# Will this change to a Trainium2 kernel pass its check?

The kernel runs 3 model parts in a row (tinyllama, hgrn, minicpm2) on the 8 cores of one Trainium2 chip. It is written with Tile and Bass and kept as a source tree under src/, which a build step joins into one file. The check builds it, runs it in the instruction-level simulator with the race detector on, and compares the outputs with a reference. The source before the change passes.

## The change

~~~diff
--- a/src/schedule.py
+++ b/src/schedule.py
@@ -39,10 +39,10 @@
     inputs.load_angles(cx)
     inputs.load(cx)
     cx.stream.feed("wo1")
-    cx.stream.feed("wgu1", count=8)
+    cx.stream.feed("wgu1", count=10)
     inputs.load_own(cx)
     vectors.load(cx)
-    cx.stream.feed("wgu1", count=p1.EARLY - 8)
+    cx.stream.feed("wgu1")
     cx.exchange = Exchange(cx, [[(name, EXCHANGES[name]) for name in group] for group in GROUPS])
 def tinyllama(cx):
     qkv1.run(cx)
@@ -50,14 +50,14 @@
     attention.run(cx, {1: lambda: attention.send(cx, A), 2: lambda: attention.send(cx, B)})
     vectors.turn(cx)
     gates.prepare(cx)
-    p1.join_ends(cx, 0, p1.EARLY)
+    p1.join_ends(cx)
     first, second = project1.run(cx, A, 0), project1.run(cx, B, 1)
     some(first, 1)
     some(second, 1)
     go(first, second)
     up, scale = mlp1.up_by_rows(cx, A), mlp1.row(cx, A)
     cx.stream.hold(some(up, 1))
-    cx.stream.feed("wgu1", "wd1", "wg2", "wp2", "wgu2", "k_past")
+    cx.stream.feed("wd1", "wg2", "wp2", "wgu2", "k_past")
     some(up, 6)
     some(scale, 1)
     some(up, 3)
--- a/src/tinyllama/mlp.py
+++ b/src/tinyllama/mlp.py
@@ -1,7 +1,6 @@
 from src.common import glu, matmul, norm, pipeline
 from src.common.ctx import ALU, BF16, F32
 from src.tinyllama.config import D, KT
-from src.tinyllama.plan import EARLY, join_ends
 W = "wgu1"
 def _tiles(i):
     return [(0, 640)] if i == 5 else [(0, i * 128), (1, 768 + i * 128)]
@@ -21,8 +20,6 @@
     hid = _hidden(cx, chunk)
     banks = [cx.bank([128, 2, n], F32, (i,)) for i in range(6)]
     for k in range(KT):
-        if k == EARLY - 4:
-            join_ends(cx, EARLY, KT)
         rhs = x[:, k // 2, (k % 2) * n : (k % 2) * n + n]
         for i in range(6):
             tiles = _tiles(i)
--- a/src/tinyllama/plan.py
+++ b/src/tinyllama/plan.py
@@ -35,9 +35,8 @@
     Load("wgu1", "in", "upB", by_ktiles(KT, 2 * HIDDEN + 64, 1, lambda ins: [(0, ins["tinyllama_w_gate"]), (HIDDEN + 64, ins["tinyllama_w_up"])])),
     Load("wd1", "in", "downB", _down + [([128, 1, 2048], _down_last, _pad)]),
 ]
-EARLY = 12
-def join_ends(cx, first, end):
-    for t in cx.stream.arrived["wgu1"][first:end]:
+def join_ends(cx):
+    for t in cx.stream.arrived["wgu1"]:
         cx.nc.scalar.copy(t[:, :, HIDDEN : HIDDEN + 64], t[:, :, 2 * HIDDEN :])
 def _half(c):
     every = [128, 8, 2 * c.n]
~~~

## Review

The diff moves all wgu1 feeds before the Exchange and runs every wgu1 join_ends copy before project1. This call asks, from the names in the diff, where feed, hold, arrived, join_ends, EARLY and wgu1 are defined and used in src/.

~~~text
$ grep -rnE 'EARLY|join_ends|wgu1|arrived|\.feed\(|def feed|\.hold\(|def hold' src
src/minicpm2/plan.py:25:    return cx.stream.arrived[name][b // STEP][:, b % STEP, k * 64 : k * 64 + 64]
src/schedule.py:41:    cx.stream.feed("wo1")
src/schedule.py:42:    cx.stream.feed("wgu1", count=8)
src/schedule.py:45:    cx.stream.feed("wgu1", count=p1.EARLY - 8)
src/schedule.py:53:    p1.join_ends(cx, 0, p1.EARLY)
src/schedule.py:59:    cx.stream.hold(some(up, 1))
src/schedule.py:60:    cx.stream.feed("wgu1", "wd1", "wg2", "wp2", "wgu2", "k_past")
src/schedule.py:82:    cx.stream.feed("wgu2_rest", "wd2")
src/schedule.py:83:    p2.join_ends(cx)
src/schedule.py:98:    cx.stream.hold(some(gated, 1))
src/schedule.py:99:    cx.stream.feed("wq3")
src/schedule.py:109:    cx.stream.hold(some(tail, 1))
src/schedule.py:110:    cx.stream.feed("v_past", "wp3")
src/schedule.py:119:    cx.stream.hold(some(asking, 1))
src/schedule.py:120:    cx.stream.feed("wgu3")
src/schedule.py:131:    cx.stream.hold(some(raised, 1))
src/schedule.py:132:    cx.stream.feed("wd3")
src/common/stream.py:19:        self.arrived = {load.name: [] for load in loads}
src/common/stream.py:21:    def feed(self, *names, count=None):
src/common/stream.py:23:            todo = self.loads[name].pieces[len(self.arrived[name]) :]
src/common/stream.py:26:    def hold(self, instruction):
src/common/stream.py:31:        tile = cx.tile(f"{name}.{len(self.arrived[name])}", shape, BF16)
src/common/stream.py:43:        self.arrived[name].append(tile)
src/common/stream.py:45:        for tile in [tile for load in (name, *more) for tile in self.arrived[load]]:
src/common/exchange.py:49:        cc, arrived, read = self.cc, self.free.pop(), self.free.pop()
src/common/exchange.py:52:            total += cc.remote_dma_broadcast_einops(dst, src, remote_sem=arrived, local_sem=read, **{form: pattern})
src/common/exchange.py:53:        cc.wait_inc(arrived, total, acquire=[dst for dst, _, _ in parts])
src/common/exchange.py:63:        cx, cc, arrived = self.cx, self.cc, self.free.pop()
src/common/exchange.py:68:                cc.remote_dma(to, what, remote_sem=arrived, pid=peer.peer_pid, routing_id=peer.peer_routing_id, dma_engine_mask=peer.peer_dma_mask)
src/common/exchange.py:71:                cc.wait_inc(arrived, engines, acquire=[dst])
src/tinyllama/inputs.py:12:            cx.stream.feed("wkv_raw")
src/tinyllama/inputs.py:13:    cx.stream.feed("wq")
src/tinyllama/inputs.py:35:    raw, wkv = cx.stream.arrived["wkv_raw"][0], cx.tile("wkv", [128, KT, 128], BF16)
src/tinyllama/mlp.py:4:from src.tinyllama.plan import EARLY, join_ends
src/tinyllama/mlp.py:5:W = "wgu1"
src/tinyllama/mlp.py:24:        if k == EARLY - 4:
src/tinyllama/mlp.py:25:            join_ends(cx, EARLY, KT)
src/tinyllama/mlp.py:53:    used = [hid, *cx.stream.arrived["wd1"]]
src/tinyllama/plan.py:35:    Load("wgu1", "in", "upB", by_ktiles(KT, 2 * HIDDEN + 64, 1, lambda ins: [(0, ins["tinyllama_w_gate"]), (HIDDEN + 64, ins["tinyllama_w_up"])])),
src/tinyllama/plan.py:38:EARLY = 12
(45 lines in all)
~~~

The grep placed feed and hold at src/common/stream.py:21 and 26, and the uses of wgu1 at schedule.py:42, 45, 60 and mlp.py:5. The order of the loads, their slots and the effect of hold are not shown there. This call asks how stream.py issues a piece, what hold orders, and where the tile is placed.

~~~text
$ cat -n src/common/stream.py | sed -n '1,60p'
1	from concourse import mybir
2	from src.common.ctx import BF16
3	RING = 4
4	class Load:
5	    def __init__(self, name, first, last, pieces):
6	        self.name, self.first, self.last, self.pieces = name, first, last, pieces
7	    def buffers(self):
8	        out = []
9	        for i, (shape, *_) in enumerate(self.pieces):
10	            size = 2
11	            for n in shape[1:]:
12	                size *= n
13	            out.append((f"{self.name}.{i}", size, self.first, self.last))
14	        return out
15	class Stream:
16	    def __init__(self, cx, loads):
17	        self.cx, self.turn, self.gate = cx, 0, None
18	        self.loads = {load.name: load for load in loads}
19	        self.arrived = {load.name: [] for load in loads}
20	        self.ring = [cx.tc.alloc_semaphore(f"weights{i}") for i in range(RING)]
21	    def feed(self, *names, count=None):
22	        for name in names:
23	            todo = self.loads[name].pieces[len(self.arrived[name]) :]
24	            for shape, fill, *prepare in todo[:count]:
25	                self._start(name, shape, fill, *prepare)
26	    def hold(self, instruction):
27	        self.gate = instruction
28	    def _start(self, name, shape, fill, prepare=None):
29	        cx, semaphore = self.cx, self.ring[self.turn % RING]
30	        self.turn += 1
31	        tile = cx.tile(f"{name}.{len(self.arrived[name])}", shape, BF16)
32	        parts = fill(cx.ins, tile)
33	        if prepare is not None:
34	            prepare(cx.nc, tile)
35	        with cx.tc.tile_critical(name="load", done={(semaphore, 16 * len(parts)): [tile]}):
36	            section = cx.tc.active_crit_inst
37	            for dst, src in parts:
38	                cx.nc.sync.dma_start(out=dst, in_=src).then_inc(semaphore, 16)
39	        if self.gate is not None:
40	            how = mybir.DependencyInfo(mybir.DependencyClass.Sync, mybir.DependencyReason.DATA)
41	            cx.tc.add_manual_dep(section, self.gate.ins.name, how, reason="weights held for an exchange")
42	            self.gate = None
43	        self.arrived[name].append(tile)
44	    def ktile(self, name, k, *more):
45	        for tile in [tile for load in (name, *more) for tile in self.arrived[load]]:
46	            if k < tile.shape[1]:
47	                return tile[:, k, :]
48	            k -= tile.shape[1]
49	        raise IndexError((name, k))
50	def by_ktiles(count, columns, chunk, parts):
51	    def piece(k, n):
52	        def fill(ins, t):
53	            out = []
54	            for at, src in parts(ins):
55	                src = src.rearrange("(kt p) n -> p kt n", p=128)[:, k : k + n]
56	                out.append((t[:, :, at : at + src.shape[2]], src))
57	            return out
58	        return [128, n, columns], fill
59	    return [piece(k, min(chunk, count - k)) for k in range(0, count, chunk)]
~~~

The grep gave the feed and hold calls at schedule.py:41-60 but not the instructions around them. This call asks in what order the feeds, the join, project1, the up product and their halves are issued in schedule.py, from the hunks of the diff there.

~~~text
$ cat -n src/schedule.py | sed -n '1,80p'
1	from concourse import bass, mybir
2	from src.common import arena, consts, matmul, vectors
3	from src.common.chunks import A, B, BODY, TAIL
4	from src.common.ctx import BF16, F32, Ctx
5	from src.common.exchange import Exchange
6	from src.common.stream import Stream
7	from src.common.weave import run as go, some
8	from src.tinyllama import plan as p1, inputs, qkv as qkv1, attention, project as project1, mlp as mlp1, finish as finish1
9	from src.hgrn import plan as p2, gates, scan, project as project2, mlp as mlp2, finish as finish2
10	from src.minicpm2 import plan as p3, cache, qkv as qkv3, scores, mix, project as project3, mlp as mlp3, finish as finish3
11	LOADS = p1.LOADS + p2.LOADS + p3.LOADS
12	BUFFERS = consts.BUFFERS + p1.BUFFERS + p2.BUFFERS + p3.BUFFERS + [b for load in LOADS for b in load.buffers()]
13	EXCHANGES = p1.EXCHANGES | p2.EXCHANGES | p3.EXCHANGES
14	GROUPS = (
15	    ("mixA", "mixB", "xg1A", "xg1B", "xg1 sums A", "xg1 sums B"),
16	    ("part1A", "y0gA", "y0g sums A"),
17	    ("zA", "part1B", "xg2A", "xg2 sums A", "y0gB", "y0g sums B"),
18	    ("zT", "xg2T", "xg2 sums T", "zD", "y0A", "part2T", "x3", "xg2D", "xg2 sums D", "part2A", "y0B"),
19	    ("m", "x4", "part2D", "y1A", "y2", "y1B"),
20	)
21	ORDERED = {getattr(mybir.EngineType, e) for e in ("PE", "Activation", "DVE", "Pool", "SP")}
22	ANY = tuple(range(7))
23	def run(tc, ins, outs):
24	    places = arena.solve(BUFFERS)
25	    with tc.tile_pool(name="arena", bufs=1) as sbuf, tc.psum_pool(name="banks", bufs=1) as psum:
26	        cx = Ctx(tc, dict(ins), outs, sbuf, psum, places)
27	        owned = bass.ds((cx.pid % 6) * 256, 256)
28	        for name in ("hgrn_w_o", "minicpm2_w_o"):
29	            cx.ins[name + "_own"] = cx.ins[name][:, owned]
30	        cx.stream = Stream(cx, LOADS)
31	        with tc.manual_schedule(engines=ORDERED):
32	            start(cx)
33	            minicpm2(cx, *hgrn(cx, tinyllama(cx)))
34	            cx.exchange.finish()
35	def start(cx):
36	    consts.warm(cx)
37	    consts.identity(cx, "ident", BF16)
38	    consts.identity(cx, "ident32", F32)
39	    inputs.load_angles(cx)
40	    inputs.load(cx)
41	    cx.stream.feed("wo1")
42	    cx.stream.feed("wgu1", count=8)
43	    inputs.load_own(cx)
44	    vectors.load(cx)
45	    cx.stream.feed("wgu1", count=p1.EARLY - 8)
46	    cx.exchange = Exchange(cx, [[(name, EXCHANGES[name]) for name in group] for group in GROUPS])
47	def tinyllama(cx):
48	    qkv1.run(cx)
49	    consts.build(cx)
50	    attention.run(cx, {1: lambda: attention.send(cx, A), 2: lambda: attention.send(cx, B)})
51	    vectors.turn(cx)
52	    gates.prepare(cx)
53	    p1.join_ends(cx, 0, p1.EARLY)
54	    first, second = project1.run(cx, A, 0), project1.run(cx, B, 1)
55	    some(first, 1)
56	    some(second, 1)
57	    go(first, second)
58	    up, scale = mlp1.up_by_rows(cx, A), mlp1.row(cx, A)
59	    cx.stream.hold(some(up, 1))
60	    cx.stream.feed("wgu1", "wd1", "wg2", "wp2", "wgu2", "k_past")
61	    some(up, 6)
62	    some(scale, 1)
63	    some(up, 3)
64	    go(scale)
65	    some(up, 4)
66	    scale, down = mlp1.row(cx, B), mlp1.down(cx, A, ANY)
67	    some(scale, 1)
68	    go(up)
69	    up = mlp1.up(cx, B, early=True)
70	    some(up, 1)
71	    go(scale)
72	    some(up, 2)
73	    go(down)
74	    return up
75	def hgrn(cx, up):
76	    summed = finish1.reduce(cx, A, 6)
77	    some(up, 2)
78	    some(summed, 1)
79	    some(up, 1)
80	    go(summed)
~~~

The grep showed that mlp.py:24-25 holds the second join_ends call, which the diff removes. This call asks which columns of the wgu1 tiles the up product reads, and in what order, in mlp.py around that hunk.

~~~text
$ cat -n src/tinyllama/mlp.py | sed -n '1,75p'
1	from src.common import glu, matmul, norm, pipeline
2	from src.common.ctx import ALU, BF16, F32
3	from src.tinyllama.config import D, KT
4	from src.tinyllama.plan import EARLY, join_ends
5	W = "wgu1"
6	def _tiles(i):
7	    return [(0, 640)] if i == 5 else [(0, i * 128), (1, 768 + i * 128)]
8	def row(cx, chunk):
9	    return norm.gathered_row(cx, cx["sums_allxg1" + chunk.name][:], chunk.groups, D, "row2", (7,), chunk.name)
10	def _hidden(cx, chunk):
11	    hid = cx.tile("hid1", [128, 6, chunk.n], BF16, chunk.name)
12	    cx.nc.gpsimd.memset(hid[64:128, 5, :], 0.0)
13	    return hid
14	def _gated(cx, i, ps, row, hid):
15	    if i == 5:
16	        glu.gated_split(cx, ps[:, 0], row[:], hid[0:64, 5, :])
17	    else:
18	        glu.gated_pair(cx, ps[:], row[:], hid[:, i, :])
19	def up_by_rows(cx, chunk):
20	    x, n = cx["xg1_all" + chunk.name], chunk.n
21	    hid = _hidden(cx, chunk)
22	    banks = [cx.bank([128, 2, n], F32, (i,)) for i in range(6)]
23	    for k in range(KT):
24	        if k == EARLY - 4:
25	            join_ends(cx, EARLY, KT)
26	        rhs = x[:, k // 2, (k % 2) * n : (k % 2) * n + n]
27	        for i in range(6):
28	            tiles = _tiles(i)
29	            for side, at in tiles:
30	                start, stop = k == 0 and side == 0, k == KT - 1 and side == tiles[-1][0]
31	                last = cx.nc.tensor.matmul(banks[i][:, side], lhsT=cx.stream.ktile(W, k)[:, at : at + 128], rhs=rhs, start=start, stop=stop)
32	        yield last
33	    for i in range(6):
34	        _gated(cx, i, banks[i], cx["row2" + chunk.name], hid)
35	def up(cx, chunk, early=False):
36	    x, n = cx["xg1_all" + chunk.name], chunk.n
37	    hid = _hidden(cx, chunk)
38	    ktiles = [(k, x[:, k // 2, (k % 2) * n : (k % 2) * n + n]) for k in range(KT)]
39	    for i in range(6):
40	        ps = cx.bank([128, 2, n], F32, (6, 0, 1, 2, 3, 4, 5))
41	        for side, at in _tiles(i):
42	            last = matmul.accumulate(cx, [(ps[:, side], lambda k, at=at: cx.stream.ktile(W, k)[:, at : at + 128])], ktiles)
43	        if early and i == 0:
44	            yield
45	        _gated(cx, i, ps, cx["row2" + chunk.name], hid)
46	        yield last
47	def down(cx, chunk, ring):
48	    hid, n = cx["hid1" + chunk.name], chunk.n
49	    part = cx.tile("part1", [128, 8, 2, n], BF16)
50	    def weights(s, m, k):
51	        at = s * 256 + m * 128
52	        return cx.stream.ktile("wd1", k)[:, at : at + 128]
53	    used = [hid, *cx.stream.arrived["wd1"]]
54	    pipeline.sums(cx, "down1", [128, 2, n], ring, 8, [(k, hid[:, k, :]) for k in range(6)], weights, used, (part, lambda s: part[:, s]))
55	    recv = cx["recv1" + chunk.name]
56	    cx.exchange.send("part1" + chunk.name, [(recv[:], part[:].rearrange("p s m t -> p s (m t)"), "R p S f -> S p R f")], form="rearrange")
57	    yield
~~~

The grep showed wgu1 declared at plan.py:35 with by_ktiles and the name upB, and EARLY at plan.py:38. This call asks how many pieces wgu1 has, of what shape, and which other loads and regions plan.py declares.

~~~text
$ cat -n src/tinyllama/plan.py | sed -n '1,80p'
1	from src.common.chunks import A, B
2	from src.common.ctx import BF16, F32
3	from src.common.stream import Load, by_ktiles
4	from src.tinyllama.config import HIDDEN, KT
5	BUFFERS = [
6	    ("x", 4096, "in", "qkv", 3), ("x_own", 1536, "in", "proj"), ("junk", 4096, "in", "qkv"), ("h1", 12288, "in", "qkv"),
7	    ("sums1", 12, "in", "qkv"), ("gain1", 32, "in", "qkv"), ("gain32", 64, "in", "qkv"), ("wkv", 4096, "in", "qkv"),
8	    ("angles", 768, "in", "qkv", 2), ("turned", 1536, "qkv", "attn", 2), ("row1", 1536, "qkv", "qkv"),
9	    ("raw_kv", 768, "qkv", "attn"), ("raw_q", 1536, "qkv", "attn"), ("rot", 1024, "attn", "attn", 6),
10	    ("qT", 1536, "qkv", "attn"), ("kT", 768, "qkv", "attn"), ("v", 384, "qkv", "attn"),
11	    ("p", 768, "attn", "attn", 7), ("pT", 768, "attn", "attn", 5),
12	    ("mixT", 768, "attn", "upA", 2), ("mix_all", 6144, "in", "proj", 2),
13	    ("xn1", 1536, "proj", "mid", 2), ("xg1", 768, "proj", "upB", 2), ("xg1_allA", 6144, "in", "upA"), ("xg1_allB", 6144, "in", "upB"),
14	    ("row2", 768, "upA", "upB", 2), ("hid1A", 2304, "upA", "upB"), ("hid1B", 2304, "upA", "downB"),
15	    ("part1", 6144, "upA", "gatesB"), ("recv1A", 6144, "proj", "upB"), ("recv1B", 6144, "upB", "mid"),
16	    ("y0", 768, "upB", "up3", 2), ("y0g", 768, "upB", "tail", 2), ("y0g_allA", 6144, "upA", "gatesA"), ("y0g_allB", 6144, "upB", "gatesB"),
17	]
18	def _p_major(name, chunk):
19	    def piece(k):
20	        def fill(ins, t):
21	            return [(t[:], ins[name].rearrange("(p kt) n -> p kt n", kt=KT)[:, k : k + chunk])]
22	        return fill
23	    return piece
24	def _kv_piece(ins, t):
25	    return [(t[:, i], ins["tinyllama_w_" + x].rearrange("(p kt) n -> p kt n", kt=KT)) for i, x in enumerate("kv")]
26	def _down_last(ins, t):
27	    return [(t[0:64, 0], ins["tinyllama_w_down"][640:704])]
28	def _pad(nc, t):
29	    nc.vector.memset(t[64:128, 0], 0.0)
30	_down = by_ktiles(5, 2048, 1, lambda ins: [(0, ins["tinyllama_w_down"][0:640])])
31	LOADS = [
32	    Load("wkv_raw", "in", "qkv", [([128, 2, KT, 64], _kv_piece)]),
33	    Load("wq", "in", "qkv", [([128, 4, 256], _p_major("tinyllama_w_q", 4)(k)) for k in range(0, KT, 4)]),
34	    Load("wo1", "in", "proj", by_ktiles(KT, 256, 4, lambda ins: [(0, ins["tinyllama_w_o"])])),
35	    Load("wgu1", "in", "upB", by_ktiles(KT, 2 * HIDDEN + 64, 1, lambda ins: [(0, ins["tinyllama_w_gate"]), (HIDDEN + 64, ins["tinyllama_w_up"])])),
36	    Load("wd1", "in", "downB", _down + [([128, 1, 2048], _down_last, _pad)]),
37	]
38	EARLY = 12
39	def join_ends(cx, first, end):
40	    for t in cx.stream.arrived["wgu1"][first:end]:
41	        cx.nc.scalar.copy(t[:, :, HIDDEN : HIDDEN + 64], t[:, :, 2 * HIDDEN :])
42	def _half(c):
43	    every = [128, 8, 2 * c.n]
44	    return {
45	        "mix": [("mix_all", c.name, every, BF16)],
46	        "xg1": [("xg1_all", c.name, every, BF16)],
47	        "xg1 sums ": [("sums_all", "xg1" + c.name, [8, c.n], F32)],
48	        "part1": [("recv1", c.name, every, BF16)],
49	        "y0g": [("y0g_all", c.name, every, BF16)],
50	        "y0g sums ": [("sums_all", "y0g" + c.name, [8, c.n], F32)],
51	        "y0": [("dram", "y0" + c.name, [8, c.n // c.groups, c.groups * 256], BF16)],
52	    }
53	EXCHANGES = {name + c.name: tiles for c in (A, B) for name, tiles in _half(c).items()}
~~~

Those lines gave the order: the new code issues all remaining wgu1 pieces before Exchange, and hold now gates wd1.0 instead of wgu1.12. Hazards: reuse of the four ring semaphores (race), SP order against other sync work (deadlock), bytes of wgu1.12 to wgu1.15, and scalar copies preceding project1. Where does lib/concourse define tile_critical and its done semaphores?

~~~text
$ grep -rnE 'def tile_critical|active_crit_inst|done: |done=|done_sem|def add_manual_dep|def manual_schedule' lib/concourse
(library or docs, not printed)
~~~

The grep pointed to lib/concourse/tile_rust.pyi lines 849-854 for tile_critical and its done argument. This call asks how a done semaphore is counted, who waits on it, and whether a second section on the same semaphore must wait for the readers of the first.

~~~text
$ cat -n lib/concourse/tile_rust.pyi | sed -n '845,924p'
(library or docs, not printed)
~~~

The first grep printed 40 of its 45 lines, so uses of the join_ends name elsewhere are not yet complete. The new order also puts wgu1.8 and wgu1.9 before load_own. Which remaining files use EARLY, or issue dma_start on the sync engine, or wait there?

~~~text
$ grep -rnE 'EARLY|def join_ends|import .*join_ends|nc\.sync\.|\.scalar\.(dma|wait)|gpsimd\.(dma|wait)|def load_own|def tile\(|def bank\(' src
src/minicpm2/finish.py:22:        nc.sync.dma_start(out=cx.outs[2][:, i * 384 : i * 384 + 384], in_=y[32 * i : 32 * i + SEQS, :])
src/minicpm2/qkv.py:8:        nc.scalar.dma_start(out=a[:, i, :], in_=cx.ins[name][0].partition_broadcast(SEQS))
src/schedule.py:45:    cx.stream.feed("wgu1", count=p1.EARLY - 8)
src/schedule.py:53:    p1.join_ends(cx, 0, p1.EARLY)
src/common/ctx.py:10:        self.pid = self.nc.sync.partition_id()
src/common/ctx.py:11:    def tile(self, name, shape, dtype, chunk=""):
src/common/ctx.py:25:    def bank(self, shape, dtype, ring):
src/common/stream.py:38:                cx.nc.sync.dma_start(out=dst, in_=src).then_inc(semaphore, 16)
src/common/vectors.py:21:    nc.sync.dma_start(out=b[:], in_=cx.ins["hgrn_b_o"][bass.ds((cx.pid % 6) * 256, 256)].unsqueeze(0))
src/common/residual.py:50:                nc.sync.dma_start(out=out[g], in_=src[g])
src/tinyllama/inputs.py:7:    nc.sync.dma_start(out=cx.tile("gain1", [128, KT], BF16)[:], in_=cx.ins["tinyllama_g_a"].rearrange("(p kt) -> p kt", kt=KT))
src/tinyllama/inputs.py:10:        nc.sync.dma_start(out=tile[:], in_=x[t])
src/tinyllama/inputs.py:18:        nc.scalar.dma_start(out=a[:, :, 0, :], in_=cx.ins[name].rearrange("(t p) e -> p t e", p=128))
src/tinyllama/inputs.py:20:def load_own(cx):
src/tinyllama/inputs.py:24:    nc.sync.dma_start(out=t[:], in_=src.rearrange("(t p) d -> p t d", p=128))
src/tinyllama/mlp.py:4:from src.tinyllama.plan import EARLY, join_ends
src/tinyllama/mlp.py:24:        if k == EARLY - 4:
src/tinyllama/mlp.py:25:            join_ends(cx, EARLY, KT)
src/tinyllama/plan.py:38:EARLY = 12
src/tinyllama/plan.py:39:def join_ends(cx, first, end):
src/tinyllama/qkv.py:34:def tile(cx, t):
src/hgrn/plan.py:31:def join_ends(cx):
~~~

The grep shows no further EARLY use, but p2.join_ends is a separate function at hgrn/plan.py:31, and sync DMA starts exist in vectors.py:21 and inputs.py:24. The lines read of the pyi stub did not state the counting rule for done. Which page of docs/ describes done semaphores, and does it order a later section on the same semaphore?

~~~text
$ grep -rnE 'done=|done semaphore|same semaphore|semaphore.*(reuse|reused|shared)' docs
(library or docs, not printed)
~~~

The grep pointed to docs/trainium-docs/programming-models/02-tile.md lines 140-160: values count from the section's entry and sections can share a semaphore. This call asks who must order two such sections, Tile or the kernel, when the first DMA may still be in flight.

~~~text
$ cat -n docs/trainium-docs/programming-models/02-tile.md | sed -n '116,172p'
(library or docs, not printed)
~~~

Lines 147-157 of 02-tile.md say that, for a semaphore listed in done=, Tile holds the increments of a section's own body back until the count of the section before it is complete, so ring reuse likely stalls SP instead of racing. Placement remains: grep gave cx.tile at src/common/ctx.py:11. How does it place tiles, and does the order of tile creation relative to load_own matter?

~~~text
$ cat -n src/common/ctx.py | sed -n '1,50p'
1	from concourse import mybir
2	BF16, F32, I32 = mybir.dt.bfloat16, mybir.dt.float32, mybir.dt.int32
3	ALU, ACT = mybir.AluOpType, mybir.ActivationFunctionType
4	BANK = 2048
5	class Ctx:
6	    def __init__(self, tc, ins, outs, sbuf, psum, places):
7	        self.tc, self.nc, self.ins, self.outs = tc, tc.nc, ins, outs
8	        self.sbuf, self.psum, self.places = sbuf, psum, places
9	        self.live, self.turns = {}, {}
10	        self.pid = self.nc.sync.partition_id()
11	    def tile(self, name, shape, dtype, chunk=""):
12	        place = name + chunk if name + chunk in self.places else name
13	        offset, step, slots = self.places[place]
14	        turn = self.turns.get(place, 0)
15	        self.turns[place] = turn + 1
16	        size = 2 if dtype == BF16 else 4
17	        for n in shape[1:]:
18	            size *= n
19	        assert size <= step, f"{name}: {size} bytes in a buffer of {step}"
20	        t = self.sbuf.tile(list(shape), dtype, offset=offset + (turn % slots) * step, name=f"{name}{turn}")
21	        self.live[name + chunk] = t
22	        return t
23	    def __getitem__(self, name):
24	        return self.live[name]
25	    def bank(self, shape, dtype, ring):
26	        turn = self.turns.get(ring, 0)
27	        self.turns[ring] = turn + 1
28	        return self.psum.tile(list(shape), dtype, offset=ring[turn % len(ring)] * BANK, name=f"bank{ring[turn % len(ring)]}")
~~~

The remaining order question is the Exchange made at schedule.py:46, now after all sixteen wgu1 tiles where wgu1.12 onward came later. From the grep hits at exchange.py:49-71: which engine does it use, and can its waits depend on loads or block SP?

~~~text
$ cat -n src/common/exchange.py | sed -n '1,80p'
1	from concourse import mybir
2	from concourse.replica_groups import get_cc_xor_peer_info
3	from src.common.ctx import F32
4	GROUPS = [list(range(8))]
5	ARMS = 256
6	FROM_ALL = "recv3"
7	DRAM = "dram"
8	SLOTS = 64
9	ROWS = "R p f -> S p R f"
10	class Exchange:
11	    def __init__(self, cx, groups):
12	        self.cx, self.groups, self.at, self.todo, self.unread = cx, groups, -1, [], {}
13	        self._open_next()
14	    def _open_next(self):
15	        self.at += 1
16	        if self.at == len(self.groups):
17	            return
18	        cx, group = self.cx, self.groups[self.at]
19	        self.todo = [name for name, _ in group]
20	        self._settle()
21	        landing = [self._landing(*tile) for _, tiles in group for tile in tiles]
22	        slots = SLOTS if self.at == 0 else 2 * len(landing)
23	        self.opening = cx.tc.collective(replica_groups=GROUPS, shared_outs=landing, sems=slots, stream=f"group{self.at % 2}")
24	        self.cc = self.opening.__enter__()
25	        self.free = list(self.cc.sems)
26	    def _landing(self, buffer, chunk, shape, dtype):
27	        cx = self.cx
28	        if buffer != DRAM:
29	            tile = cx.tile(buffer, shape, dtype, chunk)
30	            if buffer == FROM_ALL:
31	                cx.nc.gpsimd.memset(tile[:], 0.0)
32	            return tile[:]
33	        cx.live[DRAM + chunk] = cx.nc.dram_tensor(f"landing_{chunk}", list(shape), dtype)
34	        return cx[DRAM + chunk][:, :, :]
35	    def _sent(self, name):
36	        assert self.todo.pop(0) == name, name
37	        if not self.todo:
38	            self.opening.__exit__(None, None, None)
39	            self._open_next()
40	    def _settle(self, loose=2):
41	        for key in list(self.unread)[: max(len(self.unread) - loose, 0)]:
42	            cc, slot, count, sources = self.unread.pop(key)
43	            cc.wait_inc(slot, count, acquire_for_writing=sources, block_collective=True)
44	    def finish(self):
45	        self._settle(0)
46	    def send(self, name, parts, form="repeat"):
47	        assert self.todo[0] == name, (self.todo, name)
48	        self._settle(3)
49	        cc, arrived, read = self.cc, self.free.pop(), self.free.pop()
50	        total = 0
51	        for dst, src, pattern in parts:
52	            total += cc.remote_dma_broadcast_einops(dst, src, remote_sem=arrived, local_sem=read, **{form: pattern})
53	        cc.wait_inc(arrived, total, acquire=[dst for dst, _, _ in parts])
54	        count = len(parts) * self.cx.nc.gpsimd.remote_dma_broadcast_local_sem_inc
55	        self.unread[name] = (cc, read, count, [src for _, src, _ in parts])
56	        self._sent(name)
57	    def send_192(self, name, full, half, sent_full, sent_half):
58	        self.send(name, [(full, sent_full, ROWS), (half[0:64, 1:9], sent_half, ROWS), (half[64:128, 0:8], sent_half, ROWS)])
59	    def send_words(self, name, dst, src):
60	        self.send(name, [(dst[:].bitcast(F32), src[:].bitcast(F32), ROWS)])
61	    def send_to_rank0(self, name, dst, slot, src):
62	        assert self.todo[0] == name, (self.todo, name)
63	        cx, cc, arrived = self.cx, self.cc, self.free.pop()
64	        for arm in cx.tc.SwitchCoreId([mybir.EngineType.Pool], n=ARMS):
65	            rank = arm.logical % 8
66	            peer = _route(arm, rank, 0)
67	            for to, what in zip(slot(rank), src):
68	                cc.remote_dma(to, what, remote_sem=arrived, pid=peer.peer_pid, routing_id=peer.peer_routing_id, dma_engine_mask=peer.peer_dma_mask)
69	            if rank == 0:
70	                engines = len(src) * sum(bin(_route(arm, r, 0).peer_dma_mask).count("1") for r in range(8))
71	                cc.wait_inc(arrived, engines, acquire=[dst])
72	        self._sent(name)
73	def _route(arm, sender, receiver):
74	    return get_cc_xor_peer_info(arm.logical - arm.logical % 8 + sender, sender ^ receiver, node_id_4=arm.node_id_4)
~~~

Lines 11-22 of ctx.py show that a tile's offset comes from its own place name, so creation order does not move any wgu1 tile; exchange.py:44-56 show remote sends and wait_inc, with no listed wait on a weight tile. The forecast rests on those lines; the question left is whether the run agrees.

## Verdict

1. The change feeds the remaining wgu1 pieces in start, runs every wgu1 join_ends copy before project1, and leaves hold to gate wd1.0 instead of wgu1.12 (schedule.py:59-60, stream.py:39-42).
2. Bytes: plan.py:35 declares the whole wgu1 load live from "in" to "upB", and ctx.py:11-22 takes each offset from the piece's own name. BUFFERS is unchanged, so placement is too. arena.py was not read, so its respect for lifetimes is likely, not shown.
3. Semaphores: stream.py:29-30 rotates four. The Tile page (02-tile.md, critical sections) says that, for a semaphore listed in done=, an increment of a section's own body is held until the count of the section before it is complete, so reuse likely stalls SP instead of racing. The order of turns among weights is unchanged.
4. Reads: join_ends copies columns 2*HIDDEN onward into HIDDEN to HIDDEN+64 after the load. By the same page, where done= gives a tile its true value, dependent code traced after the section waits for that value, and the copies are traced before mlp.py:31 reads the tiles. The old copy at k == EARLY - 4 is therefore not needed.
5. Blocking: the scalar copies now wait for the last loads before project1. Those loads stand ahead of the gated wd1.0, and no gate is set before them. The gating matmul at k = 0 needs no wd1 tile. vectors.py and the Tile collective were not read; a cycle there stays open but is unlikely.
6. The weightiest risk, the copies blocking on scalar, likely does not make the check fail.

Forecast: passes.

## The check

~~~text
tile_stack_tinyllama_hgrn_minicpm2.py: 42 modules, 1470 lines
Relative error of output 0 in the simulator: 4.647e-03
Relative error of output 1 in the simulator: 6.338e-03
Relative error of output 2 in the simulator: 6.594e-03
1 passed
~~~

## What the pass rests on

The run passed, so the forecast held; the pass alone does not show why. plan.py's loop in join_ends runs over the pieces already listed in arrived when it is traced, and mlp.py:5-31 reads columns 640 to 767 of each piece. Does the kernel fail when four pieces are fed after join_ends?

join_ends copies only into pieces listed in arrived at its point of tracing, so the change rests on all sixteen wgu1 pieces being fed before it. The patch feeds twelve in start and the last four after some(up, 1). The fills write gate columns 0 to 703 and up columns 768 to 1471, so columns 704 to 767 of wgu1.12 to wgu1.15 stay unwritten. The matmul for i = 5 at k = 12 in up_by_rows loads columns 640 to 767 and should read unwritten SBUF.

~~~diff
--- a/src/schedule.py
+++ b/src/schedule.py
@@ -42,7 +42,7 @@
     cx.stream.feed("wgu1", count=10)
     inputs.load_own(cx)
     vectors.load(cx)
-    cx.stream.feed("wgu1")
+    cx.stream.feed("wgu1", count=2)
     cx.exchange = Exchange(cx, [[(name, EXCHANGES[name]) for name in group] for group in GROUPS])
 def tinyllama(cx):
     qkv1.run(cx)
@@ -57,7 +57,7 @@
     go(first, second)
     up, scale = mlp1.up_by_rows(cx, A), mlp1.row(cx, A)
     cx.stream.hold(some(up, 1))
-    cx.stream.feed("wd1", "wg2", "wp2", "wgu2", "k_past")
+    cx.stream.feed("wgu1", "wd1", "wg2", "wp2", "wgu2", "k_past")
     some(up, 6)
     some(scale, 1)
     some(up, 3)
~~~

bad read: the simulator should stop at the matmul of mlp.py up_by_rows with i = 5 and k = 12, reporting uninitialized columns of wgu1.12; the build should succeed.

~~~text
tile_stack_tinyllama_hgrn_minicpm2.py: 42 modules, 1470 lines
E   concourse.bass_interp.WorkerFailure: Worker process crashed during simulation: 2 (exit code 1), 3 (exit code 1), 8 (exit code 1)
E   Worker 2 raised RuntimeError: Attempt to read data for sbuf tensor wgu1.120_924 (id: 162) accessed memory that's partially uninitialized [len(self.mem_ids) = 490]
E   caused by RuntimeError: in instruction I-7743: OpDebugInfo(OpDebugInfoData { op_name: None, tensorizer_id: None, filename: Some("tile_stack_tinyllama_hgrn_minicpm2.py"), lineno: Some(794), bass_funcname: Some("tinyllama_mlp__up_by_rows"), kernel_name: Some("test_tile_stack_tinyllama_hgrn_minicpm2:timed_kernel"), 
E   (The other workers' errors are in this exception's `raised`, and on stderr.)
1 failed
~~~

## Why

In src/tinyllama/plan.py, join_ends copies the last 64 up columns into columns HIDDEN to HIDDEN + 63 of each wgu1 tile listed in arrived when its loop is traced. The fills leave that range unwritten, and up_by_rows in mlp.py reads it for i = 5. The changed start feeds all wgu1 pieces before join_ends, so one loop covers them. With the pieces from wgu1.12 on fed after that loop, the run stopped in up_by_rows with wgu1.12 partially uninitialized. The source before the change fed these pieces equally late but joined them at k == EARLY - 4, and passed. The runs do not isolate the ring semaphores or the moved hold.

Here, versions that fed, joined and then read each wgu1 tile passed; the one that fed some after its only join loop failed.

Read before the verdict: src/common/stream.py:1-60, src/schedule.py:1-80, src/tinyllama/mlp.py:1-75, src/tinyllama/plan.py:1-80, lib/concourse/tile_rust.pyi:845-924, docs/trainium-docs/programming-models/02-tile.md:116-172, src/common/ctx.py:1-50, src/common/exchange.py:1-80.
